# Will this change to a Trainium2 kernel pass its check?

The kernel runs 3 model parts in a row (gemma270, modernb, openelm) on the 8 cores of one Trainium2 chip. It is written with Tile and Bass and kept as a source tree under src/, which a build step joins into one file. The check builds it, runs it in the instruction-level simulator with the race detector on, and compares the outputs with a reference. The source before the change passes.

## The change

~~~diff
--- a/src/common/stream.py
+++ b/src/common/stream.py
@@ -1,8 +1,8 @@
 from src.common.arena import BF16
-RING, PIECE, WINDOW = 8, 2560, 6
+RING, PIECE, AHEAD = 10, 2560, 3
 class Load:
     def __init__(self, tensor, dst, src, span):
-        self.tensor, self.dst, self.src, self.span = tensor, dst, src, span
+        self.tensor, self.dst, self.src, self.span, self.sem = tensor, dst, src, span, None
         count, parts = dst.shape[1:3]
         size = (span.stop - span.start) // count
         step, cut = max(1, PIECE // size), -(-size // PIECE)
@@ -10,7 +10,7 @@
         self.pieces = [(slice(i, min(i + step, count)), part) for i in range(0, count, step) for part in cuts]
 class Stream:
     def __init__(self, k):
-        self.k, self.shelf, self.loads, self.sent, self.piece, self.live = k, k.arena.shelf["ring"], [], 0, 0, {}
+        self.k, self.shelf, self.loads, self.sent, self.turn, self.live = k, k.arena.shelf["ring"], [], 0, 0, {}
         self.sems = [k.tc.alloc_semaphore(f"stream{i}") for i in range(RING)]
     def plan(self, name, shape, src, rows=slice(None), view=None):
         size = 2
@@ -35,26 +35,32 @@
                 break
             self.sent += 1
         return out
-    def send(self, most=None, after=(), pieces=None):
-        nc, table, under_way = self.k.nc, {}, []
+    def next(self):
+        self.turn += 1
+        return self.sems[self.turn % RING]
+    def send(self, most=None, after=(), pieces=None, ahead=AHEAD):
+        nc, table, count, last, sent = self.k.nc, {}, {}, {}, []
         todo = self.ready(most, pieces)
         if not todo:
             return
-        with self.k.tc.tile_critical(name=f"stream{self.piece}", done=table):
+        with self.k.tc.tile_critical(name=f"stream{self.turn}", done=table):
             if after:
                 nc.sync.clobber_nop([nc.sync.lower_ap(t[:]) for t in after])
             for load, piece in todo:
-                if len(under_way) >= WINDOW:
-                    nc.sync.wait_ge(*under_way[-WINDOW])
-                sem = self.sems[self.piece % RING]
-                under_way.append((sem, 16 * sum(sem is other for other, _ in under_way) + 16))
+                if not sent or sent[-1] is not load:
+                    sent.append(load)
+                    started = 0
+                if started == ahead and len(sent) > 1:
+                    nc.sync.wait_ge(*last[sent[-2]])
+                started += 1
+                sem = load.sem = load.sem or self.next()
+                count[sem.name] = count.get(sem.name, 0) + 16
                 nc.sync.dma_start(load.dst[:, *piece], load.src[:, *piece]).then_inc(sem, 16)
-                table[under_way[-1]] = [load.tensor[:]]
-                self.piece += 1
-            table[under_way[0]].extend(t[:] for t in after)
+                last[load] = sem, count[sem.name]
+            table |= {point: [load.tensor[:]] for load, point in last.items()}
+            table[last[sent[0]]].extend(t[:] for t in after)
     def hold(self, *tensors):
-        sem, nc = self.sems[self.piece % RING], self.k.nc
-        self.piece += 1
+        sem, nc = self.next(), self.k.nc
         with self.k.tc.tile_critical(name="hold", done={(sem, 1): [t[:] for t in tensors]}):
             nc.sync.keepalive_nop([nc.sync.lower_ap(t[:]) for t in tensors]).then_inc(sem, 1)
     def end(self):
--- a/src/gemma/kv.py
+++ b/src/gemma/kv.py
@@ -5,35 +5,26 @@
 from src.gemma.config import CH, EPS, HALVES, KV
 ACT = mybir.ActivationFunctionType
 ALU = mybir.AluOpType
-def project(k, l, t, w):
+def make(k, l, t, w):
     nc, n, pl = k.nc, t.n, k.g
-    bk, bv = (k.arena.bank[i] for i in KV[t.g][:2])
-    with Section(k, f"g{l}_kv_{t.g.name}") as s:
-        pk, pv = wide(bk, [HALVES, n]), wide(bv, [256])[:n]
+    bk, bv, bs = (k.arena.bank[i] for i in KV[t.g])
+    pk, pv, total = wide(bk, [HALVES, n]), wide(bv, [256])[:n], wide(bs, [n])
+    with Section(k, "kv") as s:
         for e in range(HALVES):
             for ch in range(CH):
-                mm = nc.tensor.matmul(pk[:, e, :], w.k[:, ch, 128 * e : 128 * e + 128], t.h[:, ch, :], start=ch == 0, stop=ch == CH - 1)
-        s.wait(nc.scalar, s.pe(mm))
+                nc.tensor.matmul(pk[:, e, :], w.k[:, ch, 128 * e : 128 * e + 128], t.h[:, ch, :], start=ch == 0, stop=ch == CH - 1)
+        nc.scalar.activation(t.ksq[:], pk, ACT.Square)
         for ch in range(CH):
-            mm = nc.tensor.matmul(pv, t.h[:, ch, :], w.v[:, ch, :], start=ch == 0, stop=ch == CH - 1)
-        valued = s.pe(mm)
-        s.act(nc.scalar.activation(t.ksq[:], pk, ACT.Square))
+            if ch == 3:
+                summed = norms.sums(k, s, total, t.ksq)
+            nc.tensor.matmul(pv, t.h[:, ch, :], w.v[:, ch, :], start=ch == 0, stop=ch == CH - 1)
         for e in range(HALVES):
-            s.act(nc.scalar.activation(t.kg[:, e, :], pk[:, e, :], ACT.Copy, scale=pl.knorm.cols[:, e, l : l + 1]))
-        s.wait(nc.scalar, valued)
-        s.act(nc.scalar.activation(t.vs[:], pv, ACT.Copy))
-        s.ends(pe=[w.k, w.v, t.h, bk, bv], act=[bk, bv, t.ksq, t.kg, t.vs, pl.knorm.cols])
-def turn(k, l, t):
-    nc, n, c, bank = k.nc, t.n, k.c, k.arena.bank[KV[t.g][2]]
-    with Section(k, f"g{l}_kturn_{t.g.name}") as s:
-        total = wide(bank, [n])
-        rooted = norms.root(k, s, t.rk[:], total, c.eps(256, EPS), norms.sums(k, s, total, t.ksq))
-        s.dve(nc.vector.tensor_tensor(t.kt[:], t.kg[:], t.cos[:].unsqueeze(1).broadcast_to([128, HALVES, n]), ALU.mult))
+            nc.scalar.activation(t.kg[:, e, :], pk[:, e, :], ACT.Copy, scale=pl.knorm.cols[:, e, l : l + 1])
+        norms.root(k, s, t.rk[:], total, k.c.eps(256, EPS), summed)
+        nc.scalar.activation(t.vs[:], pv, ACT.Copy)
+        nc.vector.tensor_tensor(t.kt[:], t.kg[:], t.cos[:].unsqueeze(1).broadcast_to([128, HALVES, n]), ALU.mult)
         for e in range(HALVES):
-            turned = s.dve(nc.vector.tensor_tensor(t.ku[:, e, :], t.kg[:, 1 - e, :], t.sin[:, e, :], ALU.mult))
-        s.wait(nc.vector, turned)
-        turned = s.dve(nc.vector.tensor_tensor(t.kt[:], t.kt[:], t.ku[:], ALU.add))
-        s.wait(nc.vector, turned, rooted)
-        s.dve(nc.vector.tensor_tensor(t.ks[:], t.kt[:], t.rk[:].unsqueeze(1).broadcast_to([128, HALVES, n]), ALU.mult))
-        s.ends(pe=[t.ksq, c.ones, bank], act=[bank, t.rk, c.epsilon], dve=[t.kg, t.kt, t.ku, t.cos, t.sin, t.rk, t.ks])
+            nc.vector.tensor_tensor(t.ku[:, e, :], t.kg[:, 1 - e, :], t.sin[:, e, :], ALU.mult)
+        nc.vector.tensor_tensor(t.kt[:], t.kt[:], t.ku[:], ALU.add)
+        nc.vector.tensor_tensor(t.ks[:], t.kt[:], t.rk[:].unsqueeze(1).broadcast_to([128, HALVES, n]), ALU.mult)
 
--- a/src/gemma/order.py
+++ b/src/gemma/order.py
@@ -37,10 +37,9 @@
     a, b = (pl.tok[g] for g in GROUPS)
     if l == 0:
         with Flow(k, "g0_keys"):
-            kv.project(k, l, a, w)
             load.angles(k, a)
+            kv.make(k, l, a, w)
             load.enter(k, b)
-            kv.turn(k, l, a)
         send(k, l, a)
         load.mask(k)
     with Flow(k, f"g{l}_ask"):
@@ -48,10 +47,10 @@
         norm.root(k, b, ((ENTER[B][2], 0), DOWN[B][2])[l])
         norm.pre(k, b)
         query.project(k, l, a, w)
-        kv.project(k, l, b, w)
+        list(query.turn(k, a))
         if l == 0:
             load.angles(k, b)
-        kv.turn(k, l, b)
+        kv.make(k, l, b, w)
     send(k, l, b)
     k.stream.send(after=[b.ks, b.vs])
     if l == 1:
@@ -60,15 +59,14 @@
         query.project(k, l, b, w)
         attend(k, l, a, b, w)
         gated(k, l, a, b, w)
-    k.stream.free(w.k, w.v, w.q, w.o, *w.gate, *w.up)
-    k.stream.send((2, 4)[l])
+        down(k, l, a, b, w)
+    k.stream.free(w.k, w.v, w.q, w.o, *w.gate, *w.up, w.down)
     if l == 0:
+        k.stream.send(2, ahead=2)
         ahead.loads(k)
-    with Flow(k, f"g{l}_down"):
-        down(k, l, a, b, w)
-    k.stream.free(w.down)
-    if l == 0:
         send(k, 1, a)
+    else:
+        k.stream.send(4, ahead=2)
 def gated(k, l, a, b, w):
     nc, pl = k.nc, k.g
     norm.weigh(k, b, OUT[B][0], pl.norm[2 + l])
@@ -102,15 +100,16 @@
     else:
         hand.pick(k, a, 8, 32)
     proj.down(k, l, b, w, range(2, 5))
+    norm.weigh(k, b, DOWN[B][0], pl.norm[6 + l])
     if l == 0:
         norm.root(k, a, DOWN[A][2])
         norm.pre(k, a)
-    norm.weigh(k, b, DOWN[B][0], pl.norm[6 + l])
     norm.root(k, b, DOWN[B][1])
     if l == 0:
+        beat(k, 3, 2, 4)
         norm.post(k, b)
-        kv.project(k, 1, a, k.gw[1])
-        kv.turn(k, 1, a)
+        kv.make(k, 1, a, k.gw[1])
+        beat(k, 3, 4, 4)
     else:
         hand.pick_ahead(k, b, 40, 32)
         hand.hand(k, (5, 6))
@@ -127,13 +126,15 @@
     query.roots(k, l, a)
     score[0](), score[1]()
     query.roots(k, l, b)
-    score[4](A)
     top[0](), soft[0](), top[1](), soft[1]()
-    beat(k, 4, 4, 4)
+    asked = query.turn(k, b)
+    next(asked)
+    beat(k, 4, 5, 4)
     scale[0](), turn[0]()
-    beat(k, 4, 2, 4)
+    next(asked)
     scale[1](), turn[1]()
-    score[3](A), mix[0](), keep[0](), mix[1](), keep[1]()
+    next(asked)
+    score[4](A), mix[0](), keep[0](), score[3](A), mix[1](), keep[1]()
     score[4](B), score[3](B)
     top[4](), soft[4](), top[3](), soft[3]()
     if l:
--- a/src/gemma/query.py
+++ b/src/gemma/query.py
@@ -7,31 +7,26 @@
 ALU = mybir.AluOpType
 def project(k, l, t, w):
     nc, n, pl = k.nc, t.n, k.g
-    banks = [k.arena.bank[i] for i in QUERY[t.g]]
-    with Section(k, f"g{l}_query_{t.g.name}") as s:
-        for e in range(HALVES):
-            pq = wide(banks[e], [HEADS, n])
-            for h in range(HEADS):
-                at = 256 * h + 128 * e
-                for ch in range(CH):
-                    mm = nc.tensor.matmul(pq[:, h, :], w.q[:, ch, at : at + 128], t.h[:, ch, :], start=ch == 0, stop=ch == CH - 1)
-            asked = s.pe(mm)
-            s.wait(nc.scalar, asked)
-            gained = s.act(nc.scalar.activation(t.qg[:, e], pq, ACT.Copy, scale=pl.qnorm.cols[:, e, l : l + 1]))
-            s.act(nc.scalar.activation(t.qsq[:, e].rearrange("p b h a -> p h b a"), pq.rearrange("p h (b a) -> p h b a", a=32), ACT.Square))
-            s.wait(nc.vector, gained)
-            s.dve(nc.vector.tensor_tensor(t.qt[:, e], t.qg[:, e], t.cos[:].unsqueeze(1).broadcast_to([128, HEADS, n]), ALU.mult))
-        for e in range(HALVES):
-            turned = s.dve(nc.vector.tensor_tensor(t.qu[:, e], t.qg[:, 1 - e], t.sin[:, e, :].unsqueeze(1).broadcast_to([128, HEADS, n]), ALU.mult))
-        s.wait(nc.vector, turned)
-        for e in range(HALVES):
-            split = [a[:, e].rearrange("p h (b a) -> p h b a", a=32) for a in (t.qt, t.qu)]
-            s.dve(nc.vector.tensor_tensor(t.q[:, e].rearrange("p b h a -> p h b a"), *split, ALU.add))
-        s.ends(
-            pe=[w.q, t.h, *banks],
-            act=[*banks, t.qg, t.qsq, pl.qnorm.cols],
-            dve=[t.qg, t.cos, t.sin, t.qt, t.qu, t.q],
-        )
+    for e in range(HALVES):
+        pq = wide(k.arena.bank[QUERY[t.g][e]], [HEADS, n])
+        for h in range(HEADS):
+            at = 256 * h + 128 * e
+            for ch in range(CH):
+                nc.tensor.matmul(pq[:, h, :], w.q[:, ch, at : at + 128], t.h[:, ch, :], start=ch == 0, stop=ch == CH - 1)
+        nc.scalar.activation(t.qg[:, e], pq, ACT.Copy, scale=pl.qnorm.cols[:, e, l : l + 1])
+        nc.scalar.activation(t.qsq[:, e].rearrange("p b h a -> p h b a"), pq.rearrange("p h (b a) -> p h b a", a=32), ACT.Square)
+def turn(k, t):
+    nc, every = k.nc, [128, HEADS, t.n]
+    for e in range(HALVES):
+        nc.vector.tensor_tensor(t.qt[:, e], t.qg[:, e], t.cos[:].unsqueeze(1).broadcast_to(every), ALU.mult)
+    yield
+    for e in range(HALVES):
+        nc.vector.tensor_tensor(t.qu[:, e], t.qg[:, 1 - e], t.sin[:, e, :].unsqueeze(1).broadcast_to(every), ALU.mult)
+    yield
+    for e in range(HALVES):
+        split = [a[:, e].rearrange("p h (b a) -> p h b a", a=32) for a in (t.qt, t.qu)]
+        nc.vector.tensor_tensor(t.q[:, e].rearrange("p b h a -> p h b a"), *split, ALU.add)
+    yield
 def roots(k, l, t):
     nc, c, n, bank = k.nc, k.c, t.n, k.arena.bank[ROWS[t.g]]
     with Section(k, f"g{l}_roots_{t.g.name}") as s:
~~~

## Review

The diff rewrites Stream.send in src/common/stream.py so that all pieces of one load share one semaphore from a ring of 10, chosen by next(). Which loads does ready() return, how are they split over several send calls, and how do free and end treat them?

~~~text
$ cat -n src/common/stream.py | sed -n '1,75p'
1	from src.common.arena import BF16
2	RING, PIECE, WINDOW = 8, 2560, 6
3	class Load:
4	    def __init__(self, tensor, dst, src, span):
5	        self.tensor, self.dst, self.src, self.span = tensor, dst, src, span
6	        count, parts = dst.shape[1:3]
7	        size = (span.stop - span.start) // count
8	        step, cut = max(1, PIECE // size), -(-size // PIECE)
9	        cuts = [slice(parts * i // cut, parts * (i + 1) // cut) for i in range(cut)]
10	        self.pieces = [(slice(i, min(i + step, count)), part) for i in range(0, count, step) for part in cuts]
11	class Stream:
12	    def __init__(self, k):
13	        self.k, self.shelf, self.loads, self.sent, self.piece, self.live = k, k.arena.shelf["ring"], [], 0, 0, {}
14	        self.sems = [k.tc.alloc_semaphore(f"stream{i}") for i in range(RING)]
15	    def plan(self, name, shape, src, rows=slice(None), view=None):
16	        size = 2
17	        for n in shape[1:]:
18	            size *= n
19	        if self.shelf.at + size > self.shelf.end:
20	            self.shelf.reopen()
21	        first = self.shelf.at
22	        tensor = self.shelf.put(name, shape, BF16)
23	        self.loads.append(Load(tensor, view(tensor[:]) if view else tensor[rows], src, range(first, self.shelf.at)))
24	        return tensor
25	    def ready(self, most, pieces):
26	        out = []
27	        for load in self.loads[self.sent : self.sent + (most or len(self.loads))]:
28	            held = [other for name, other in self.live.items() if name != load.tensor.name]
29	            if any(load.span.start < other.stop and other.start < load.span.stop for other in held):
30	                break
31	            self.live[load.tensor.name] = load.span
32	            while load.pieces and len(out) != pieces:
33	                out.append((load, load.pieces.pop(0)))
34	            if load.pieces:
35	                break
36	            self.sent += 1
37	        return out
38	    def send(self, most=None, after=(), pieces=None):
39	        nc, table, under_way = self.k.nc, {}, []
40	        todo = self.ready(most, pieces)
41	        if not todo:
42	            return
43	        with self.k.tc.tile_critical(name=f"stream{self.piece}", done=table):
44	            if after:
45	                nc.sync.clobber_nop([nc.sync.lower_ap(t[:]) for t in after])
46	            for load, piece in todo:
47	                if len(under_way) >= WINDOW:
48	                    nc.sync.wait_ge(*under_way[-WINDOW])
49	                sem = self.sems[self.piece % RING]
50	                under_way.append((sem, 16 * sum(sem is other for other, _ in under_way) + 16))
51	                nc.sync.dma_start(load.dst[:, *piece], load.src[:, *piece]).then_inc(sem, 16)
52	                table[under_way[-1]] = [load.tensor[:]]
53	                self.piece += 1
54	            table[under_way[0]].extend(t[:] for t in after)
55	    def hold(self, *tensors):
56	        sem, nc = self.sems[self.piece % RING], self.k.nc
57	        self.piece += 1
58	        with self.k.tc.tile_critical(name="hold", done={(sem, 1): [t[:] for t in tensors]}):
59	            nc.sync.keepalive_nop([nc.sync.lower_ap(t[:]) for t in tensors]).then_inc(sem, 1)
60	    def end(self):
61	        assert self.sent == len(self.loads), f"not loaded: {[load.tensor.name for load in self.loads[self.sent :]]}"
62	    def free(self, *tensors):
63	        for tensor in tensors:
64	            del self.live[tensor.name]
65	def packed(matrix, rows=128):
66	    return matrix.rearrange("(p c) n -> p c n", p=rows)
67	def blocks(matrix, rows=128):
68	    return matrix.rearrange("(c p) n -> p c n", p=rows)
69	def groups(matrix, each, rows=128):
70	    return matrix.rearrange("(c p e) n -> p c e n", p=rows, e=each)
71	def grouped(each):
72	    return lambda t: t.rearrange("p (c e) n -> p c e n", e=each)
~~~

The lines showed that ready() can stop inside a load when pieces is given, so a later send resumes it; the new load.sem would then be reused by a later critical with count restarted at zero. How do tile_critical and its done table treat the base value and earlier users of a semaphore?

~~~text
$ grep -rnE 'tile_critical|done_table|\bdone\b' lib/concourse
(library or docs, not printed)
~~~

The first read left open how loads are cut over sends. Which places in src call send, plan, beat, hold, free or the semaphores of the stream, with which counts of loads and pieces?

~~~text
$ grep -rnE 'stream\.|beat\(|kv\.(project|turn|make)|\.plan\(|WINDOW|RING|alloc_semaphore' src
src/modernb/order.py:17:        beat(k, 3, 6, 4)
src/modernb/order.py:18:    k.stream.send(after=[k.m.hand])
src/modernb/order.py:25:        beat(k, 3, 2, 4)
src/modernb/order.py:28:        beat(k, 3, 2, 4)
src/modernb/order.py:36:        beat(k, 0, 3, 4)
src/modernb/order.py:45:    k.stream.free(w.k, w.q, w.v, w.o, w.gate, w.up, w.down)
src/modernb/order.py:46:    k.stream.send(5)
src/modernb/plan.py:44:            return k.stream.plan("m_w" + name, [P, rows // P, cols], split(k.ins["modernb_w_" + name][:, :]))
src/modernb/plan.py:48:        self.down = k.stream.plan("m_wdown", [P, HT, D], groups(k.ins["modernb_w_down"][:, :], EACH), view=grouped(EACH))
src/modernb/out.py:16:        beat(k, IDLE, 2, 4)
src/modernb/out.py:21:        beat(k, IDLE, 3, 4)
src/modernb/out.py:27:        beat(k, IDLE, 4, 4)
src/gemma/order.py:18:    k.stream.send(3)
src/gemma/order.py:26:        beat(k, 6, 5, 4)
src/gemma/order.py:30:        beat(k, 6, 2, 4)
src/gemma/order.py:34:        beat(k, 6, 2, 4)
src/gemma/order.py:40:            kv.project(k, l, a, w)
src/gemma/order.py:43:            kv.turn(k, l, a)
src/gemma/order.py:51:        kv.project(k, l, b, w)
src/gemma/order.py:54:        kv.turn(k, l, b)
src/gemma/order.py:56:    k.stream.send(after=[b.ks, b.vs])
src/gemma/order.py:63:    k.stream.free(w.k, w.v, w.q, w.o, *w.gate, *w.up)
src/gemma/order.py:64:    k.stream.send((2, 4)[l])
src/gemma/order.py:69:    k.stream.free(w.down)
src/gemma/order.py:112:        kv.project(k, 1, a, k.gw[1])
src/gemma/order.py:113:        kv.turn(k, 1, a)
src/gemma/order.py:132:    beat(k, 4, 4, 4)
src/gemma/order.py:134:    beat(k, 4, 2, 4)
src/gemma/plan.py:71:            return k.stream.plan(name, shape, **split)
src/common/stream.py:2:RING, PIECE, WINDOW = 8, 2560, 6
src/common/stream.py:14:        self.sems = [k.tc.alloc_semaphore(f"stream{i}") for i in range(RING)]
src/common/stream.py:47:                if len(under_way) >= WINDOW:
src/common/stream.py:48:                    nc.sync.wait_ge(*under_way[-WINDOW])
src/common/stream.py:49:                sem = self.sems[self.piece % RING]
src/common/stream.py:56:        sem, nc = self.sems[self.piece % RING], self.k.nc
src/common/order.py:5:        self.sets = [{lane: tc.alloc_semaphore(f"s{i}_{lane}") for lane in LANES} for i in range(SETS)]
src/common/order.py:17:        self.sems = {"load": self.k.tc.alloc_semaphore(self.name)} if self.alone else self.k.lanes.next()
src/common/pulse.py:3:def beat(k, bank, count, width=1):
src/openelm/order.py:12:    k.stream.free(k.kpast)
src/openelm/order.py:13:    k.stream.send(after=[k.m.rows])
(48 lines in all)
~~~

The library grep pointed to tile_critical at lib/concourse/tile_rust.pyi line 849. The src grep showed every stream.send, and none of those calls passes pieces; its first 40 lines hold six send and three plan calls. How does tile_critical treat counts, shared semaphores and the clears before reuse?

~~~text
$ cat -n lib/concourse/tile_rust.pyi | sed -n '846,922p'
(library or docs, not printed)
~~~

The stub showed the signature of tile_critical and left the treatment of counts and of semaphores open. Which passages in docs say what done= promises, how the count is based, and when a semaphore may be used again?

~~~text
$ grep -rnE 'done=|tile_critical.*(sem|clear)|done table|`done`' docs
(library or docs, not printed)
~~~

The docs grep pointed to lines 135 to 160 of docs/trainium-docs/programming-models/02-tile.md; line 147 bases counts at the section entry and permits shared semaphores. What must the body and its waits satisfy there, and who orders successive sections on one semaphore?

~~~text
$ cat -n docs/trainium-docs/programming-models/02-tile.md | sed -n '116,166p'
(library or docs, not printed)
~~~

Line 147 counts values from section entry and line 157 makes this core's increment of a semaphore listed in done= wait for the previous section's full count, so reuse of such a semaphore between these sections is ordered; two loads on one semaphore within one section would not be. The diff moves the layer-0 send behind down, which calls kv.make with k.gw[1]. Which send brings those weights?

~~~text
$ cat -n src/gemma/order.py | sed -n '1,80p'
1	from functools import partial
2	from src import ahead
3	from src.common import consts, gains
4	from src.common.flow import Flow
5	from src.common.pulse import beat
6	from src.gemma import attn, gate, kv, load, norm, proj, query
7	from src.gemma.config import A, B, DOWN, ENTER, GROUPS, OUT
8	from src.modernb import enter as hand
9	def start(k):
10	    nc, pl = k.nc, k.g
11	    pid = nc.scalar.partition_id()
12	    load.small(k, nc.sync, pl.norm)
13	    load.small(k, nc.sync, pl.knorm, pl.qnorm)
14	    nc.scalar.preload_act_table_set("natural_log_exp_and_others")
15	    for t in pl.tok.values():
16	        load.rows(k, t, nc.scalar, pid)
17	        load.turns(k, t, nc.scalar, pid)
18	    k.stream.send(3)
19	    k.pid = nc.sync.partition_id()
20	    load.key_places(k, nc.sync)
21	    load.row_places(k, nc.sync, k.pid)
22	def enter(k):
23	    pl, bank = k.g, k.arena.bank
24	    consts.build(k)
25	    with Flow(k, "g_enter"):
26	        beat(k, 6, 5, 4)
27	        for i, g in enumerate((pl.norm, pl.knorm, pl.qnorm)):
28	            gains.turn(k, g, bank[(2, 5, 7)[i]])
29	        load.enter(k, pl.tok[A])
30	        beat(k, 6, 2, 4)
31	        norm.gained(k, pl.tok[A], pl.norm[0])
32	        norm.root(k, pl.tok[A], (ENTER[A][2], 0))
33	        norm.pre(k, pl.tok[A])
34	        beat(k, 6, 2, 4)
35	def layer(k, l):
36	    pl, w = k.g, k.gw[l]
37	    a, b = (pl.tok[g] for g in GROUPS)
38	    if l == 0:
39	        with Flow(k, "g0_keys"):
40	            kv.project(k, l, a, w)
41	            load.angles(k, a)
42	            load.enter(k, b)
43	            kv.turn(k, l, a)
44	        send(k, l, a)
45	        load.mask(k)
46	    with Flow(k, f"g{l}_ask"):
47	        norm.gained(k, b, pl.norm[l])
48	        norm.root(k, b, ((ENTER[B][2], 0), DOWN[B][2])[l])
49	        norm.pre(k, b)
50	        query.project(k, l, a, w)
51	        kv.project(k, l, b, w)
52	        if l == 0:
53	            load.angles(k, b)
54	        kv.turn(k, l, b)
55	    send(k, l, b)
56	    k.stream.send(after=[b.ks, b.vs])
57	    if l == 1:
58	        ahead.masks(k)
59	    with Flow(k, f"g{l}_attend"):
60	        query.project(k, l, b, w)
61	        attend(k, l, a, b, w)
62	        gated(k, l, a, b, w)
63	    k.stream.free(w.k, w.v, w.q, w.o, *w.gate, *w.up)
64	    k.stream.send((2, 4)[l])
65	    if l == 0:
66	        ahead.loads(k)
67	    with Flow(k, f"g{l}_down"):
68	        down(k, l, a, b, w)
69	    k.stream.free(w.down)
70	    if l == 0:
71	        send(k, 1, a)
72	def gated(k, l, a, b, w):
73	    nc, pl = k.nc, k.g
74	    norm.weigh(k, b, OUT[B][0], pl.norm[2 + l])
75	    gate.multiply(k, a, w, 0, False)
76	    norm.root(k, b, OUT[B][1])
77	    norm.post(k, b)
78	    norm.gained(k, b, pl.norm[4 + l])
79	    gate.multiply(k, a, w, 0, True)
80	    gate.multiply(k, a, w, 1, False)
~~~

The grep named src/gemma/plan.py line 71 as the place that plans the gemma loads. In which order and with which shapes are the gemma weights planned?

~~~text
$ cat -n src/gemma/plan.py | sed -n '1,80p'
1	from src.common.arena import BF16, F32, P
2	from src.common.gains import Gains
3	from src.common.stream import grouped, groups, packed
4	from src.gemma.config import CH, D, EACH, GROUPS, HALVES, HEADS, HT
5	class Tokens:
6	    def __init__(self, k, g):
7	        self.g, self.n = g, g.n
8	    def early(self, work):
9	        n, s = self.n, "_" + self.g.name
10	        self.cos = work("g_cos" + s, [P, n])
11	        self.sin = work("g_sin" + s, [P, 2, n])
12	        self.kg = work("g_kg" + s, [P, HALVES, n])
13	        self.ksq = work("g_ksq" + s, [P, HALVES, n])
14	        self.kt = work("g_kt" + s, [P, HALVES, n], F32)
15	        self.ku = work("g_ku" + s, [P, HALVES, n], F32)
16	        self.rk = work("g_rk" + s, [P, n], F32)
17	        self.ks = work("g_ks" + s, [P, HALVES, n])
18	        self.vs = work("g_vs" + s, [n, 256])
19	        self.q = work("g_q" + s, [P, HALVES, n // 32, HEADS, 32])
20	        self.rq = work("g_rq" + s, [P, n // 32], F32)
21	        self.nrq = work("g_nrq" + s, [P, n // 32], F32)
22	        self.mix = work("g_mix" + s, [P, HALVES, HEADS, n])
23	    def late(self, shelf):
24	        work, n, s = shelf.put, self.n, "_" + self.g.name
25	        self.sq = work("g_sq" + s, [P, CH, n])
26	        self.rs = work("g_rs" + s, [P, n], F32)
27	        self.y = work("g_y" + s, [P, CH, n], F32)
28	        self.h = work("g_h" + s, [P, CH, n])
29	        self.x = work("g_x" + s, [P, CH, n], F32)
30	        self.out = shelf.arena.shelf["side"].put("g_rows" + s, [n, D])
31	        back = shelf.at
32	        self.qg = work("g_qg" + s, [P, HALVES, HEADS, n])
33	        self.qsq = work("g_qsq" + s, [P, HALVES, n // 32, HEADS, 32])
34	        self.qt = work("g_qt" + s, [P, HALVES, HEADS, n])
35	        self.qu = work("g_qu" + s, [P, HALVES, HEADS, n])
36	        end, shelf.at = shelf.at, back
37	        self.gel = [work(f"g_gel{i}" + s, [P, HT // self.g.turns, n]) for i in range(2)]
38	        self.hid = work("g_hid" + s, [P, HT, n])
39	        assert shelf.at <= end
40	        shelf.at = end
41	class Plan:
42	    def __init__(self, k):
43	        work, wire, const = (k.arena.shelf[n].put for n in ("work", "wire", "const"))
44	        self.tok = {g: Tokens(k, g) for g in GROUPS}
45	        for i, t in enumerate(self.tok.values()):
46	            at = [k.arena.shelf["work"].at + 2560 * j for j in (i, 2 + i)]
47	            t.rows = k.arena.at(f"g_pairs_{t.g.name}", [t.n // 2, 2, D], BF16, at[0])
48	            t.turns = k.arena.at(f"g_turns_{t.g.name}", [t.n // 2, 2, 2, P], BF16, at[1])
49	        self.p = [work(f"g_p{i}", [P, 1280]) for i in range(2)]
50	        self.pt = [work(f"g_pt{i}", [P, 10, P]) for i in range(2)]
51	        self.stat = [work(f"g_stat{i}", [P, 16], F32) for i in range(2)]
52	        for t in self.tok.values():
53	            t.early(work)
54	        for t in self.tok.values():
55	            t.late(k.arena.shelf["work"])
56	        self.keys = [{g: wire(f"g_keys{l}_{g.name}", [P, 8, HALVES, g.n]) for g in GROUPS} for l in range(2)]
57	        self.vals = [{g: wire(f"g_vals{l}_{g.name}", [P, g.n // 16, 256]) for g in GROUPS} for l in range(2)]
58	        self.y0 = k.nc.dram_tensor("y0_all", [8, 160, D], BF16, addr_space="Shared")
59	        self.causal = const("g_causal", [P, 256])
60	        self.places = k.arena.shelf["side"].put("g_places", [P, 256], F32)
61	        self.place = k.arena.shelf["side"].put("g_place", [P, 1], F32)
62	        self.norm = Gains(k, "g_norm", ["gemma270_g_" + n for n in ("a", "a2", "m", "m2")], D, CH, 1.0, D**0.5)
63	        self.qnorm = Gains(k, "g_qnorm", ["gemma270_g_qn"], 256, 1, 0.0, 16.0 * 0.0625)
64	        self.knorm = Gains(k, "g_knorm", ["gemma270_g_kn"], 256, 1, 0.0, 16.0)
65	class Weights:
66	    def __init__(self, k, layer):
67	        def plan(name, rows, cols, each=None, first=0):
68	            src = k.ins["gemma270_w_" + name][layer, :, first : first + cols]
69	            name, shape = f"g{layer}_{name}{first or ''}", [P, rows // P, cols]
70	            split = dict(src=groups(src, each), view=grouped(each)) if each else dict(src=packed(src))
71	            return k.stream.plan(name, shape, **split)
72	        self.k, self.v, self.q = plan("k", D, 256), plan("v", D, 256), plan("q", D, 1024)
73	        self.o = plan("o", 1024, D, HALVES)
74	        halves = [[plan(name, D, 1024, first=first) for name in ("gate", "up")] for first in (0, 1024)]
75	        self.gate, self.up = zip(*halves)
76	        self.down = plan("down", 2048, D, EACH)
~~~

The gemma plan lines gave nine loads per layer, in the order k, v, q, o, gate, up, gate, up, down; the start sends three and line 56 sends everything that fits. Which later loads are in that send is still open. How large is the ring shelf and what are D, CH, HT and EACH?

~~~text
$ grep -rnE 'ring|reopen|class Shelf|self\.at\b|Shelf\(|^(D|F|CH|HT|EACH|KV|QUERY|ROWS|DOWN|ENTER|OUT|H|P|HALVES|HEADS)\b.*=|\bD, |nc\.(tensor|sync).*(wait|dma)|Weights\(|Plan\(|kpast|stream = |keep_order|hold\(|order\.layer|\blayer\(' src
src/modernb/config.py:1:D, CH = 768, 6
src/modernb/config.py:3:HT, EACH = 9, 3
src/modernb/config.py:11:QUERY = (6, 7)
src/modernb/config.py:17:DOWN, ROWS = 7, (5, 6)
src/modernb/order.py:8:def layer(k):
src/modernb/plan.py:4:from src.modernb.config import ALL, CH, D, EACH, HALO, HT, OWN, PAIRS, RUNS
src/modernb/plan.py:7:        k.arena.shelf["work"].reopen()
src/modernb/plan.py:18:        self.norm = Gains(k, "m_norm", ["modernb_g_a"], D, CH, 0.0, 1.0, "cache")
src/modernb/plan.py:19:        self.norm2 = Gains(k, "m_norm2", ["modernb_g_m"], D, CH, 0.0, D**0.5, "cache")
src/modernb/plan.py:45:        self.k, self.q, self.v = (plan(n, D, D) for n in "kqv")
src/modernb/plan.py:46:        self.o = plan("o", D, D, blocks)
src/modernb/plan.py:47:        self.gate, self.up = plan("gate", D, 1152), plan("up", D, 1152)
src/modernb/out.py:6:from src.modernb.config import CH, D, EPS, IDLE, MEAN, OUT, OWN, PAIRS, SUMS
src/modernb/out.py:23:        centered = s.dve(nc.vector.scalar_tensor_tensor(pl.c[:], mean, -1.0 / D, pl.x[:], ALU.mult, ALU.add))
src/modernb/out.py:24:        rooted = norms.root(k, s, pl.rs[:], squared, c.eps(D, EPS), norms.squares(k, s, squared, pl.c[:], pl.sq[:], [centered]))
src/schedule.py:14:                gemma.layer(k, l)
src/schedule.py:15:            modernb.layer(k)
src/schedule.py:16:            openelm.layer(k)
src/gemma/norm.py:5:from src.gemma.config import CH, D, EPS
src/gemma/norm.py:12:        norms.root(k, s, t.rs[:], total, k.c.eps(D, EPS), norms.sums(k, s, total, t.sq))
src/gemma/config.py:1:D, CH = 640, 5
src/gemma/config.py:2:HEADS, HALVES = 4, 2
src/gemma/config.py:3:HT = 16
src/gemma/config.py:14:EACH = 4
src/gemma/config.py:15:ENTER = {A: (0, 2, 4), B: (0, 7, 7)}
src/gemma/config.py:16:KV = {A: (5, 6, 4), B: (0, 1, 7)}
src/gemma/config.py:17:QUERY = {A: (2, 3), B: (5, 6)}
src/gemma/config.py:18:ROWS = {A: 4, B: 7}
src/gemma/config.py:22:OUT = {A: ((7, 0), (7, 320), (7, 384)), B: ((5, 0), (6, 0), (6, 256))}
src/gemma/config.py:24:DOWN = {A: ((4, 0), (7, 0), (7, 256)), B: ((0, 0), (1, 0), (1, 256))}
src/gemma/order.py:35:def layer(k, l):
src/gemma/plan.py:4:from src.gemma.config import CH, D, EACH, GROUPS, HALVES, HEADS, HT
src/gemma/plan.py:62:        self.norm = Gains(k, "g_norm", ["gemma270_g_" + n for n in ("a", "a2", "m", "m2")], D, CH, 1.0, D**0.5)
src/gemma/plan.py:72:        self.k, self.v, self.q = plan("k", D, 256), plan("v", D, 256), plan("q", D, 1024)
src/gemma/plan.py:73:        self.o = plan("o", 1024, D, HALVES)
src/gemma/plan.py:74:        halves = [[plan(name, D, 1024, first=first) for name in ("gate", "up")] for first in (0, 1024)]
src/gemma/plan.py:76:        self.down = plan("down", 2048, D, EACH)
src/common/arena.py:5:P = 128
src/common/arena.py:12:    "ring": (108 * 1024, 99 * 1024 + 512),
src/common/arena.py:15:class Shelf:
(80 lines in all)
~~~

The last grep gave src/common/arena.py line 12 for the ring, and its 40-line limit cut the list, as it had cut the earlier stream grep at src/openelm/order.py line 13. Which loads does openelm plan, and which sends there limit pieces or hold tensors, so that a load would be resumed on its semaphore?

~~~text
$ grep -rnE 'stream|plan\(|pieces|hold\(|shape|for .* in |^[A-Z, ]+ = ' src/openelm
src/openelm/config.py:1:D, CH, EACH = 1536, 12, 4
src/openelm/config.py:2:OWN, ALL = 3, 24
src/openelm/config.py:3:QT, KV = 6, 3
src/openelm/config.py:4:NT = QT + 2
src/openelm/config.py:5:ROWS, KT = 120, 8
src/openelm/config.py:6:NEW = 4
src/openelm/config.py:7:N = NEW + ROWS
src/openelm/config.py:8:PAIRS = OWN * KV
src/openelm/config.py:9:COLS = PAIRS * 4
src/openelm/config.py:10:HIDDEN, HT = 448, 4
src/openelm/config.py:11:SENT = CH * OWN // 2 + CH * OWN
src/openelm/config.py:12:EPS = 1e-6
src/openelm/config.py:13:CACHE = (4, 6, 0, 2)
src/openelm/config.py:14:ENTER = (0, 1)
src/openelm/config.py:15:QKV, VALS, SUMS, TURNED, SWAPPED = 2, 3, 4, 5, 6
src/openelm/config.py:16:SCORE, TOP, SPREAD, TOTAL, MIX, BOTH = 0, 1, 2, 3, 4, 5
src/openelm/config.py:17:OUT, NORM = 7, 6
src/openelm/config.py:18:GATE, DOWN, SUM, FINAL = (0, 1), 2, 3, (4, 5)
src/openelm/mlp.py:6:ACT = mybir.ActivationFunctionType
src/openelm/mlp.py:7:ALU = mybir.AluOpType
src/openelm/mlp.py:10:    banks = [k.arena.bank[i] for i in GATE]
src/openelm/mlp.py:13:        pg, pu = (wide(b, [HT, ALL]) for b in banks)
src/openelm/mlp.py:15:        for dst, wt in ((pg, w.gate), (pu, w.up)):
src/openelm/mlp.py:16:            for i in range(HT):
src/openelm/mlp.py:18:                for ch in range(CH):
src/openelm/mlp.py:32:        for m in range(CH):
src/openelm/mlp.py:33:            for i in range(HT):
src/openelm/mlp.py:41:    bs, *banks = (k.arena.bank[i] for i in (SUM, *FINAL))
src/openelm/mlp.py:44:        for r in range(8):
src/openelm/mlp.py:49:        for i, bank in enumerate(banks):
src/openelm/mlp.py:51:            for m in range(CH // 2):
src/openelm/mlp.py:54:            for g in range(CH // EACH):
src/openelm/mlp.py:55:                chunks = [m for m in range(EACH * g, EACH * g + EACH) if m // (CH // 2) == i]
src/openelm/order.py:9:        for i in range(9):
src/openelm/order.py:12:    k.stream.free(k.kpast)
src/openelm/order.py:13:    k.stream.send(after=[k.m.rows])
src/openelm/order.py:21:    for r in range(8):
src/openelm/order.py:28:    k.stream.hold(pl.every)
src/openelm/order.py:35:    k.stream.hold(pl.parts)
src/openelm/order.py:41:    k.stream.end()
(88 lines in all)
~~~

The openelm grep showed send at line 13, two hold calls and end at line 41, none with pieces, but it stopped at order.py line 41 before any plan file. Which loads follow modernb's in plan order, and does any send in src pass pieces?

~~~text
$ grep -rnE 'pieces|plan\([^)]*,|stream\.(send|hold|plan|free)|^def (plan|loads)|class (Section|Flow)|self\.(done|waits?|ends)\b' src
src/modernb/order.py:18:    k.stream.send(after=[k.m.hand])
src/modernb/order.py:45:    k.stream.free(w.k, w.q, w.v, w.o, w.gate, w.up, w.down)
src/modernb/order.py:46:    k.stream.send(5)
src/modernb/plan.py:43:        def plan(name, rows, cols, split=packed):
src/modernb/plan.py:44:            return k.stream.plan("m_w" + name, [P, rows // P, cols], split(k.ins["modernb_w_" + name][:, :]))
src/modernb/plan.py:45:        self.k, self.q, self.v = (plan(n, D, D) for n in "kqv")
src/modernb/plan.py:46:        self.o = plan("o", D, D, blocks)
src/modernb/plan.py:47:        self.gate, self.up = plan("gate", D, 1152), plan("up", D, 1152)
src/modernb/plan.py:48:        self.down = k.stream.plan("m_wdown", [P, HT, D], groups(k.ins["modernb_w_down"][:, :], EACH), view=grouped(EACH))
src/gemma/order.py:18:    k.stream.send(3)
src/gemma/order.py:56:    k.stream.send(after=[b.ks, b.vs])
src/gemma/order.py:63:    k.stream.free(w.k, w.v, w.q, w.o, *w.gate, *w.up)
src/gemma/order.py:64:    k.stream.send((2, 4)[l])
src/gemma/order.py:69:    k.stream.free(w.down)
src/gemma/plan.py:67:        def plan(name, rows, cols, each=None, first=0):
src/gemma/plan.py:71:            return k.stream.plan(name, shape, **split)
src/gemma/plan.py:72:        self.k, self.v, self.q = plan("k", D, 256), plan("v", D, 256), plan("q", D, 1024)
src/gemma/plan.py:73:        self.o = plan("o", 1024, D, HALVES)
src/gemma/plan.py:74:        halves = [[plan(name, D, 1024, first=first) for name in ("gate", "up")] for first in (0, 1024)]
src/gemma/plan.py:76:        self.down = plan("down", 2048, D, EACH)
src/common/flow.py:8:        self.waits, self.marked, self.value, self.tensors, self.known = [], False, 0, {}, None
src/common/flow.py:30:class Flow:
src/common/flow.py:90:        self.wait(op, {other: at for other, at in needs.items() if at > self.known[lane][other]})
src/common/stream.py:10:        self.pieces = [(slice(i, min(i + step, count)), part) for i in range(0, count, step) for part in cuts]
src/common/stream.py:15:    def plan(self, name, shape, src, rows=slice(None), view=None):
src/common/stream.py:25:    def ready(self, most, pieces):
src/common/stream.py:32:            while load.pieces and len(out) != pieces:
src/common/stream.py:33:                out.append((load, load.pieces.pop(0)))
src/common/stream.py:34:            if load.pieces:
src/common/stream.py:38:    def send(self, most=None, after=(), pieces=None):
src/common/stream.py:40:        todo = self.ready(most, pieces)
src/common/order.py:10:class Section:
src/common/order.py:56:                self.done((lane, self.count[lane]), *lanes.pop(lane, ()))
src/openelm/order.py:12:    k.stream.free(k.kpast)
src/openelm/order.py:13:    k.stream.send(after=[k.m.rows])
src/openelm/order.py:28:    k.stream.hold(pl.every)
src/openelm/order.py:35:    k.stream.hold(pl.parts)
src/openelm/plan.py:50:    return k.stream.plan("e_" + name, [P, PAIRS, KT * 64], src, rows=slice(first, first + ROWS))
src/openelm/plan.py:53:        ins, plan = k.ins, k.stream.plan
src/openelm/plan.py:55:            return plan("e_w" + n, [P, CH, width], groups(ins["openelm_w_" + n][:, :], EACH), view=grouped(EACH))
(44 lines in all)
~~~

The printed openelm/plan.py lines show no piece limit, but 44 matches exceed the 40 printed, so later plan lines stay open. kv.make and query.turn drop s.wait and s.ends; src/common/flow.py lines 30 and 90 name class Flow and its added waits. Does Flow record every access and order matmuls and aliases itself?

~~~text
$ cat -n src/common/flow.py | sed -n '24,103p'
24	        self.reader = {}
25	        self.bank = {}
26	    def words(self, table, key):
27	        if key not in table:
28	            table[key] = np.full((4, 512), -1, np.int32)
29	        return table[key]
30	class Flow:
31	    def __init__(self, k, name):
32	        self.k, self.name = k, name
33	        self.ops, self.order, self.memory = [], {lane: [] for lane in LANES}, Memory()
34	        self.known = {lane: dict.fromkeys(LANES, -1) for lane in LANES}
35	    def __enter__(self):
36	        assert not self.k.flow, "a flow is open"
37	        self.nc, self.k.flow = Recorder(self, self.k.nc), self
38	        return self
39	    def __exit__(self, *error):
40	        self.k.flow = None
41	        if not error[0]:
42	            self.issue()
43	    def place(self, ap):
44	        where = self.k.arena.where.get(ap.tensor.name)
45	        assert where, f"{ap.tensor.name} has no place in the arena"
46	        space, base, size = where
47	        width = WIDTH[ap.dtype]
48	        row = size // width
49	        (step, count), *dims = ap.ap
50	        first, at = divmod(ap.offset, row)
51	        last = first + (step // row) * (count - 1) if count > 1 else first
52	        groups = list(range(first // 32, last // 32 + 1))
53	        at = np.array([at])
54	        for step, count in dims:
55	            at = np.unique((at[:, None] + step * np.arange(count if step else 1)[None, :]).ravel())
56	        words = (base + at * width) // 2
57	        if space == "psum":
58	            return groups, sorted({int(w) // 1024 for w in words})
59	        if width == 4:
60	            words = np.concatenate([words, words + 1])
61	        return groups, {int(b): words[words // 512 == b] % 512 for b in np.unique(words // 512)}
62	    def add(self, lane, engine, method, args, kwargs):
63	        op = Op(lane, len(self.order[lane]), engine, method, args, kwargs)
64	        number, memory = len(self.ops), self.memory
65	        self.ops.append(op)
66	        self.order[lane].append(op)
67	        named = [(i == 0, a) for i, a in enumerate(args)] + [(n in ("out", "accum_out"), a) for n, a in kwargs.items()]
68	        operands = [(out, a) for out, a in named if hasattr(a, "tensor") and hasattr(a, "ap")]
69	        needs, placed = {}, []
70	        for out, a in operands:
71	            op.tensors[a.tensor.name] = a.tensor
72	            groups, words = self.place(a)
73	            placed.append((out, groups, words))
74	            if isinstance(words, list):
75	                for other in LANES:
76	                    if other != lane:
77	                        last = max(memory.bank.get((b, g, other), -1) for b in words for g in groups)
78	                        needs[other] = max(needs.get(other, -1), last)
79	                continue
80	            for block, w in words.items():
81	                found = set(np.unique(memory.words(memory.writer, block)[np.ix_(groups, w)]).tolist()) - {-1}
82	                for other in (self.ops[n] for n in found):
83	                    if other.lane != lane or (not out and lane != "pe"):
84	                        needs[other.lane] = max(needs.get(other.lane, -1), other.at)
85	                if out:
86	                    for other in LANES:
87	                        if other != lane and (block, other) in memory.reader:
88	                            last = int(memory.reader[block, other][np.ix_(groups, w)].max())
89	                            needs[other] = max(needs.get(other, -1), last)
90	        self.wait(op, {other: at for other, at in needs.items() if at > self.known[lane][other]})
91	        for out, groups, words in placed:
92	            if isinstance(words, list):
93	                memory.bank.update({(b, g, lane): op.at for b in words for g in groups})
94	                continue
95	            for block, w in words.items():
96	                table = memory.words(memory.writer, block) if out else memory.words(memory.reader, (block, lane))
97	                table[np.ix_(groups, w)] = number if out else op.at
98	        return op
99	    def wait(self, op, needs):
100	        known = self.known[op.lane]
101	        wanted = {other: self.order[other][at] for other, at in needs.items()}
102	        for other, last in wanted.items():
103	            if not any(o != other and w.known[other] >= last.at for o, w in wanted.items()):
~~~

Flow.add (src/common/flow.py lines 62 to 98) records operands by SBUF words and PSUM banks and adds cross-lane waits, and same-lane waits outside pe for reads, so the dropped s.wait calls have a replacement. Among the open points are bank 3 of the new beats, the unread score code and the last openelm plan lines. Does the changed kernel pass the check?

## Verdict

1. Stream.send now gives a load one semaphore from ten. No printed send passes pieces, so loads are not resumed there. With done=, the values of a listed semaphore count from section entry, and this core's increment of it waits for the previous section's full count. Waits and done values name a load's last count, which needs all its pieces.
2. Two loads in one section would share a semaphore only beyond ten loads. The ring has 99*1024+512 = 101888 bytes (likely the size). Layer 0 takes 87040; k and v of layer 1 end at 92160; q would end at 102400 and reopens onto live bytes. The layer-0 send at line 56 therefore carries eight loads. Of the later sends, those with counts 2, 4 and 5 take at most that many loads; the others are likely under ten too, but the openelm plan was not read completely.
3. The late send(2) brings layer-1 q and o. kv.make in down needs k and v, which the eight-load send already brought, so no bad read follows. w.down is freed after down.
4. kv.make and query.turn hold no s.wait calls. Their calls lie inside Flow, whose add computes waits from words and banks (flow.py 70 to 90).
5. Query B is turned before score[4](A); score[0] and score[1] likely read only group A. This stays open, weighed low.
6. The new beats write bank 3 in down. Whether an unread result lies there is open, likely not.
The heaviest risk, semaphore sharing in one send, comes out clean on the lines read.

Forecast: passes.

## The check

~~~text
tile_stack_gemma270_modernb_openelm.py: 43 modules, 1939 lines
Relative error of output 0 in the simulator: 5.701e-03
Relative error of output 1 in the simulator: 6.490e-03
Relative error of output 2 in the simulator: 6.877e-03
1 passed
~~~

## What the pass rests on

The check passed with three outputs printed, which leaves open what carries the safety; the candidate is the separate semaphore that next() gives each load of one section. Do the docs count DMAs of one engine that increment one semaphore as ordered, or as able to finish in any order?

~~~text
$ grep -rnE 'SemaphoreRace|semaphore race|any order|out of order|same queue' docs
(library or docs, not printed)
~~~

The docs grep gave line 427 of docs/trainium-docs/engines/05-dma-engines.md: order between DMAs comes from a completed semaphore wait. It did not show the race detector's own view. With one semaphore for all loads of a section, does the detector report waits that the increments of a following load can meet?

In Stream.send, each load of a section counts on its own semaphore from a ring of ten, so the value last[load] is reached only when all pieces of that load have landed. With a ring of one, k, v and q of the first send(3) share a semaphore: the values for k and v are 16 and 32, while pieces of the following load may already be in flight. Increments of a later load can then meet the wait of an earlier one, likely a SemaphoreRace.

~~~diff
--- a/src/common/stream.py
+++ b/src/common/stream.py
@@ -1,5 +1,5 @@
 from src.common.arena import BF16
-RING, PIECE, AHEAD = 10, 2560, 3
+RING, PIECE, AHEAD = 1, 2560, 3
 class Load:
     def __init__(self, tensor, dst, src, span):
         self.tensor, self.dst, self.src, self.span, self.sem = tensor, dst, src, span, None
~~~

The build likely succeeds, then the simulator stops with a SemaphoreRace on stream0, at a wait for the value of one load that the DMA increments of the following load can also meet.

~~~text
tile_stack_gemma270_modernb_openelm.py: 43 modules, 1939 lines
E   concourse.bass_interp.WorkerRaceCondition: Worker process crashed during simulation: 1 (exit code 1), 2 (exit code 1), 3 (exit code 1), 4 (exit code 1), 5 (exit code 1), 6 (exit code 1), 7 (exit code 1), 8 (exit code 1)
E   Worker 1 raised bass_rust.SemaphoreRace: SP (I-358) waits for semaphore $111 stream0 >= 32, which can be met by SP (I-352) (incremented it to 16), SP (I-353) (incremented it to 32) and also by SP (I-355) (incremented it to 64), SP (I-356) (incremented it to 80): on hardware the wait may pass after either.
E   (The other workers' errors are in this exception's `raised`, and on stderr.)
1 failed
~~~

## Why

In src/common/stream.py, the changed Stream.send counts all pieces of a load on one semaphore, which next() takes in turn from ten. Its wait and its done table name the count after the load's last piece sent. The run with RING = 1 bears out that separate semaphores matter: SP waited for stream0 >= 32, the count after k and v, while later increments, to 64 and 80, could also meet it, a SemaphoreRace. That run does not show that ten are needed, nor does it test the waits of Flow in src/common/flow.py, on which kv.make and query.turn rely. In these runs, waits on the stream semaphores held where no later DMA's increment could stand in for one of the awaited count, and one wait failed where a later load's increments could.

Read before the verdict: src/common/stream.py:1-75, lib/concourse/tile_rust.pyi:846-922, docs/trainium-docs/programming-models/02-tile.md:116-166, src/gemma/order.py:1-80, src/gemma/plan.py:1-80, src/common/flow.py:24-103.
